# Will this change to a Trainium2 kernel pass its check?

The kernel runs 3 model parts in a row (whispd, granmoe, helium) on the 8 cores of one Trainium2 chip. It is written with Tile and Bass and kept as a source tree under src/, which a build step joins into one file. The check builds it, runs it in the instruction-level simulator with the race detector on, and compares the outputs with a reference. The source before the change passes.

## The change

~~~diff
--- a/src/granmoe/loads.py
+++ b/src/granmoe/loads.py
@@ -5,9 +5,8 @@
     rows = [(k.t.moe_gain_in[:, s : s + n], gain[f : f + 128 * n].rearrange("(p c) -> p c", c=n)) for s, f, n in BLOCKS]
     return rows + [(k.t.gates[:], k.ins["granmoe_gates"][:, :])]
 GATES = {
-    (0, "wg"): [("kv.in1", 8)],
-    (0, "wd"): [(f"heads2.{g}", 4) for g in range(4)],
-    (1, "wd"): [(f"y0.{r}", 2) for r in range(6)],
+    (1, "wg"): [*((f"heads2.{g}", 4) for g in range(4)), ("heads2.left", 16)],
+    (2, "wg"): [(f"y0.{r}", 2) for r in range(6)],
 }
 def weights(k):
     out = []
--- a/src/schedule.py
+++ b/src/schedule.py
@@ -8,72 +8,72 @@
 from src.helium import tokens as helium_tokens
 from src.whispd import cross_attn, cross_kv, cross_q, handover, loads, mlp, norms, out_proj, qkv, self_attn
 def emit(k):
-    every = loads.weights(k) + granmoe_loads.weights(k) + helium_loads.weights(k)
+    first, second = loads.weights(k)
+    every = first + second + granmoe_loads.weights(k) + helium_loads.weights(k)
     index = {load.name: i for i, load in enumerate(every)}
-    enter(k, every)
+    enter(k, every, len(first))
     whispd(k, index)
     granmoe(k, index)
     helium(k, index)
     settle(k)
-def enter(k, every):
+def enter(k, every, n):
     vectors.fetch(k, k.act, "gain", loads.group(k, "gain"))
     stream.issue(k, every[:1], 0)
+    vectors.fetch(k, k.sp, "kv", loads.group(k, "kv"))
+    stream.issue(k, every[1:n], 1)
     vectors.fetch(k, k.sp, "qkv", loads.group(k, "qkv"))
-    stream.issue(k, every[1:], 1)
+    stream.issue(k, every[n:], n)
     tables.logs(k)
     k.locate()
     consts.emit(k)
     exchange.meet(k)
-    for name in ("kv", "cross", "mlp"):
+    for name in ("cross", "mlp"):
         vectors.fetch(k, k.pool, name, loads.group(k, name))
     vectors.fetch(k, k.pool, "granmoe", granmoe_loads.vectors(k))
     vectors.fetch(k, k.pool, "helium", helium_loads.vectors(k))
+def source_tile(k, i, index):
+    cross_kv.keys(k, i, index)
+    cross_kv.values(k, i, index)
+    if i < cross_kv.OWN - 1:
+        cross_kv.turned(k, i + 1, index)
+        cross_kv.lifted(k, i + 1)
 def whispd(k, index):
     t = k.t
     k.pe.wait_ge(k.sem("consts.pool"), 1)
-    warm.spin(k, 46)
-    qkv.seed(k)
+    warm.spin(k, 36)
     norms.enter(k, index)
-    qkv.emit(k, index)
     cross_kv.turned(k, 0, index)
     cross_kv.lifted(k, 0)
+    source_tile(k, 0, index)
+    norms.turn_in(k)
+    cross_kv.copies(k, 0)
+    for i in (1, 2, 3):
+        source_tile(k, i, index)
+        cross_kv.copies(k, i)
+    cross_kv.piece(k, 0)
+    qkv.seed(k)
+    qkv.emit(k, index)
     self_attn.scores(k)
     self_attn.maxima(k)
-    cross_kv.keys(k, 0, index)
+    cross_kv.keys(k, 4, index)
     self_attn.shift(k)
-    cross_kv.values(k, 0, index)
+    cross_kv.values(k, 4, index)
     self_attn.mix(k)
-    cross_kv.turned(k, 1, index)
-    cross_kv.lifted(k, 1)
+    cross_kv.turned(k, 5, index)
     self_attn.turned(k)
     out_proj.gather(k, "heads", t.mix_t, t.mix_all, ("self.dve", 5))
-    cross_kv.copies(k, 0)
-    out_proj.seed_x(k, index)
-    for i in (1, 2):
-        cross_kv.keys(k, i, index)
-        cross_kv.values(k, i, index)
-        cross_kv.copies(k, i)
-        cross_kv.turned(k, i + 1, index)
-        cross_kv.lifted(k, i + 1)
-    cross_kv.turned(k, 4, index)
-    cross_kv.lifted(k, 4)
-    norms.other_gains(k)
-    cross_q.seed(k)
-    out_proj.project(k, "heads", index, "wo", t.mix_all)
-    for i in (3, 4):
-        cross_kv.keys(k, i, index)
-        cross_kv.values(k, i, index)
-    norms.before_cross(k)
-    cross_kv.copies(k, 3)
-    cross_kv.piece(k, 0)
-    cross_kv.turned(k, 5, index)
-    cross_q.emit(k, index)
     cross_kv.lifted(k, 5)
     cross_kv.copies(k, 4)
-    cross_kv.keys(k, 5, index)
-    cross_kv.values(k, 5, index)
-    cross_kv.copies(k, 5, by_act=True)
+    out_proj.seed_x(k, index)
+    source_tile(k, 5, index)
+    cross_kv.copies(k, 5)
     cross_kv.piece(k, 1)
+    cross_q.seed(k)
+    warm.spin(k, 16)
+    norms.other_gains(k)
+    out_proj.project(k, "heads", index, "wo", t.mix_all)
+    norms.before_cross(k)
+    cross_q.emit(k, index)
     out_proj.seed_bias(k)
     cross_attn.emit(k)
     cross_attn.finish(k)
--- a/src/whispd/cross_kv.py
+++ b/src/whispd/cross_kv.py
@@ -20,9 +20,7 @@
     t, ps, mem_t = k.t, k.ps[5 + i % 2], k.t.mem_t[:, i % 2]
     if i == 0:
         need(k, k.pe, index, "wck.0")
-        wait(k, k.pe, ("qkv.dve", 2), ("vec.kv", 48))
-    if i == 1:
-        wait(k, k.pe, ("self.dve", 4))
+        wait(k, k.pe, ("vec.kv", 32), ("consts.dve", 2))
     wait(k, k.pe, ("kv.out", max(3 * i - 3, 0)), ("kv.mem_t", i + 1))
     for n, (out, cols) in enumerate(pair_and_third(ps, 128)):
         row(k.pe, out, t.rows[0:1, B_CK + cols.start : B_CK + cols.stop], t.ones[0:1, 0:128], opens=n == 0)
--- a/src/whispd/cross_q.py
+++ b/src/whispd/cross_q.py
@@ -5,7 +5,7 @@
 from src.whispd.config import B_CQ, E
 from src.whispd.qkv import pair_and_third
 def seed(k):
-    wait(k, k.pe, ("vec.cross", 48))
+    wait(k, k.pe, ("vec.cross", 64))
     for i, (out, cols) in enumerate(pair_and_third(k.ps[4], 96)):
         row(k.pe, out, k.t.rows[0:1, B_CQ + cols.start : B_CQ + cols.stop], k.t.ones[0:1, 0:96], opens=i == 0)
 def emit(k, index):
--- a/src/whispd/loads.py
+++ b/src/whispd/loads.py
@@ -11,8 +11,8 @@
 GROUPS = {
     "gain": ("g_a", "b_a"),
     "qkv": ("b_q", "b_k", "b_v"),
-    "kv": ("b_ck", "b_cv", "b_o"),
-    "cross": ("g_c", "b_c", "b_cq"),
+    "kv": ("b_ck", "b_cv"),
+    "cross": ("b_o", "g_c", "b_c", "b_cq"),
     "mlp": ("b_co", "g_m", "b_m", "b_up", "b_down"),
 }
 def group(k, name):
@@ -24,19 +24,22 @@
     mem = k.ins["whispd_mem"].rearrange("(i p) d -> p i d", p=128)
     down = k.ins["whispd_w_down"].rearrange("(m p) n -> p m n", p=128)
     mem = [Load(f"mem.{i}", k.t.mem[:, 3 * i : 3 * i + 3, :], mem[:, 3 * i : 3 * i + 3, :]) for i in range(2)]
-    return [
+    first = [
         Load("x", k.t.x[:], k.ins["whispd_x"].rearrange("(p r) d -> r p d", p=2)),
-        *_rows(k, "wq", "w_q"),
-        *_rows(k, "wk", "w_k"),
-        *_rows(k, "wv", "w_v"),
         mem[0],
         *_rows(k, "wck", "w_ck"),
         *_rows(k, "wcv", "w_cv"),
         mem[1],
+    ]
+    heads = (*((f"heads.{g}", 4) for g in range(4)), ("heads.left", 16))
+    return first, [
+        *_rows(k, "wq", "w_q"),
+        *_rows(k, "wk", "w_k"),
+        *_rows(k, "wv", "w_v"),
         *_rows(k, "wo", "w_o", 2),
         *_rows(k, "wcq", "w_cq"),
-        *_rows(k, "wco", "w_co", 2),
-        *_rows(k, "wup", "w_up", 2, tuple((f"heads.{g}", 4) for g in range(4))),
+        *_rows(k, "wco", "w_co", 2, heads),
+        *_rows(k, "wup", "w_up", 2),
         *[Load(f"wdown.{i}", k.t.wdown[:, 3 * i : 3 * i + 3, :], down[:, 3 * i : 3 * i + 3, :]) for i in range(2)],
     ]
 
--- a/src/whispd/norms.py
+++ b/src/whispd/norms.py
@@ -15,10 +15,12 @@
     k.dve.tensor_copy(out=t.gains[:, 0:12], in_=t.gains_in[:, 0:12]).then_inc(k.sem("gains.dve"), 1)
     k.dve.wait_ge(k.sem("gains.dve"), 1)
     k.act.wait_ge(k.sem("gains.dve"), 1)
+def turn_in(k):
+    t = k.t
     ready = [[("ln_a.dve", 8 + 2 * i), ("consts.pool", 1)] for i in range(2)]
     prenorm.transposed(k, "ln_a", 2, _of(k, c.GAIN_A), _of(k, c.BIAS_A), 2, t.h_t, ready)
 def other_gains(k):
-    wait(k, k.dve, ("vec.cross", 48), ("vec.mlp", 80))
+    wait(k, k.dve, ("vec.cross", 64), ("vec.mlp", 80))
     k.dve.tensor_copy(out=k.t.gains[:, 12:36], in_=k.t.gains_in[:, 12:36]).then_inc(k.sem("gains.dve"), 1)
     k.dve.wait_ge(k.sem("gains.dve"), 2)
     k.act.wait_ge(k.sem("gains.dve"), 2)
--- a/src/whispd/out_proj.py
+++ b/src/whispd/out_proj.py
@@ -7,7 +7,7 @@
 HALVES = ((0, 0, 512), (1, 512, 768))
 def seed_x(k, index):
     need(k, k.pe, index, "x")
-    wait(k, k.pe, ("vec.kv", 48))
+    wait(k, k.pe, ("vec.cross", 64))
     x = k.t.x[:].rearrange("q p d -> q (p d)")
     for bank, lo, hi in HALVES:
         out = k.ps[bank][0:ROWS, 0 : hi - lo]
--- a/src/whispd/qkv.py
+++ b/src/whispd/qkv.py
@@ -1,33 +1,29 @@
 from src.common.kinds import ds
 from src.common.matmul import chain, row
 from src.common.order import wait
-from src.common.prenorm import ORDER, ready
 from src.common.stream import need
 from src.whispd.config import B_K, B_Q, B_V, E, ROWS
 def pair_and_third(bank, n):
     return ((bank[:, 0:n], slice(0, 2 * E)), (bank[0:E, n : 2 * n], slice(2 * E, 3 * E)))
 def seed(k):
     t, ps = k.t, k.ps
-    wait(k, k.pe, ("vec.qkv", 48), ("consts.dve", 2))
-    for bank, first in ((4, B_Q), (5, B_K)):
+    wait(k, k.pe, ("vec.qkv", 48), ("consts.dve", 2), ("ln_a.lo", 3), ("ln_a.hi", 3))
+    for bank, first in ((4, B_Q), (2, B_K)):
         for i, (out, cols) in enumerate(pair_and_third(ps[bank], 192)):
             row(k.pe, out, t.rows[0:1, first + cols.start : first + cols.stop], t.ones[0:1, 0:192], opens=i == 0)
     for j in range(2):
-        row(k.pe, ps[6][0:ROWS, j * 192 : j * 192 + 192], t.ones[0:1, 0:96], t.rows[0:1, B_V : B_V + 192], opens=j == 0)
+        row(k.pe, ps[3][0:ROWS, j * 192 : j * 192 + 192], t.ones[0:1, 0:96], t.rows[0:1, B_V : B_V + 192], opens=j == 0)
 def emit(k, index):
     t, ps, pe = k.t, k.ps, k.pe
     done = k.sem("qkv.pe")
-    for bank, name in ((4, "wq"), (5, "wk")):
+    for bank, name in ((4, "wq"), (2, "wk")):
         need(k, pe, index, name + ".0")
         for out, cols in pair_and_third(ps[bank], 192):
-            for c in ORDER:
-                if bank == 4 and cols.start == 0:
-                    ready(k, pe, "ln_a", c)
-                last = chain(pe, out, [(getattr(t, name)[:, c, cols], t.h_t[:, c, :])])
+            last = chain(pe, out, [(getattr(t, name)[:, c, cols], t.h_t[:, c, :]) for c in range(6)])
         last.then_inc(done, 1)
     need(k, pe, index, "wv.0")
     for j in range(2):
-        last = chain(pe, ps[6][0:ROWS, j * 192 : j * 192 + 192], [(t.h_t[:, c, j * 96 : j * 96 + 96], t.wv[:, c, :]) for c in range(6)])
+        last = chain(pe, ps[3][0:ROWS, j * 192 : j * 192 + 192], [(t.h_t[:, c, j * 96 : j * 96 + 96], t.wv[:, c, :]) for c in range(6)])
     last.then_inc(done, 1)
     copies(k)
 def copies(k):
@@ -38,8 +34,8 @@
     k.act.copy(out=t.queries[0:E, 0:3:2, :], in_=both[:, :, mine]).then_inc(act, 1)
     k.act.copy(out=t.queries[0:E, 1, :], in_=ps[4][E : 2 * E, mine]).then_inc(act, 1)
     k.dve.wait_ge(k.sem("qkv.pe"), 2)
-    k.dve.tensor_copy(out=t.keys[0:E, 0:3:2, :], in_=ps[5][0:E, 0:384].rearrange("e (h r) -> e h r", h=2)).then_inc(dve, 1)
-    k.dve.tensor_copy(out=t.keys[0:E, 1, :], in_=ps[5][E : 2 * E, 0:192]).then_inc(dve, 1)
+    k.dve.tensor_copy(out=t.keys[0:E, 0:3:2, :], in_=ps[2][0:E, 0:384].rearrange("e (h r) -> e h r", h=2)).then_inc(dve, 1)
+    k.dve.tensor_copy(out=t.keys[0:E, 1, :], in_=ps[2][E : 2 * E, 0:192]).then_inc(dve, 1)
     k.act.wait_ge(k.sem("qkv.pe"), 3)
-    k.act.copy(out=t.values[:, :, :, 0:E], in_=ps[6][0:ROWS, 0:384].rearrange("r (j h e) -> r j h e", j=2, h=3)).then_inc(act, 1)
+    k.act.copy(out=t.values[:, :, :, 0:E], in_=ps[3][0:ROWS, 0:384].rearrange("r (j h e) -> r j h e", j=2, h=3)).then_inc(act, 1)
 
--- a/src/whispd/self_attn.py
+++ b/src/whispd/self_attn.py
@@ -4,12 +4,12 @@
 from src.common.order import wait
 from src.common.transpose import turn
 from src.whispd.config import E, HEADS, ROWS, SCALE, WIDE
-SHIFTED = (4, 3)
+SHIFTED = (4, 2)
 def scores(k):
     t, ps, pe = k.t, k.ps, k.pe
     ident = t.ident[0:ROWS, 0:ROWS]
     wait(k, pe, ("consts.pool", 5), ("qkv.act", 2), ("qkv.dve", 2))
-    for bank, heads in ((2, (0, 1)), (3, (2,))):
+    for bank, heads in ((4, (0, 1)), (2, (2,))):
         n = len(heads)
         wide = t.mask[:, ds(k.at.pe_mask, 192)].rearrange("q (o r) -> q o r", o=1).broadcast_to([ROWS, n, 192])
         chain(pe, ps[bank][0:ROWS, 0 : n * 192].rearrange("q (h r) -> q h r", h=n), [(ident, wide)], opens=True)
@@ -20,15 +20,15 @@
     t, ps, pe = k.t, k.ps, k.pe
     done, dve = k.sem("self.pe"), k.sem("self.dve")
     k.dve.wait_ge(done, 1)
-    softmax.negated_max(k.dve, t.neg[:, 0:2], ps[2][0:ROWS, 0:384].rearrange("q (h r) -> q h r", h=2)).then_inc(dve, 1)
+    softmax.negated_max(k.dve, t.neg[:, 0:2], ps[4][0:ROWS, 0:384].rearrange("q (h r) -> q h r", h=2)).then_inc(dve, 1)
     k.dve.wait_ge(done, 2)
-    softmax.negated_max(k.dve, t.neg[:, 2:3], ps[3][0:ROWS, 0:192]).then_inc(dve, 1)
+    softmax.negated_max(k.dve, t.neg[:, 2:3], ps[2][0:ROWS, 0:192]).then_inc(dve, 1)
     wait(k, pe, ("qkv.act", 3), ("self.dve", 2))
     for h in range(HEADS):
-        last = softmax.max_row(pe, ps[6][E : E + 1, h * 96 : h * 96 + 96], t.neg[:, h : h + 1], t.ident)
+        last = softmax.max_row(pe, ps[3][E : E + 1, h * 96 : h * 96 + 96], t.neg[:, h : h + 1], t.ident)
     last.then_inc(done, 1)
     k.act.wait_ge(done, 3)
-    k.act.copy(out=t.queries[E : E + 1], in_=ps[6][E : E + 1, 0:288].rearrange("e (h q) -> e h q", h=3)).then_inc(k.sem("self.act"), 1)
+    k.act.copy(out=t.queries[E : E + 1], in_=ps[3][E : E + 1, 0:288].rearrange("e (h q) -> e h q", h=3)).then_inc(k.sem("self.act"), 1)
 def shift(k):
     t, ps, pe = k.t, k.ps, k.pe
     done = k.sem("self.pe")
@@ -50,15 +50,15 @@
     for j in range(2):
         wait(k, pe, ("self.act", 2 + j))
         for h in range(HEADS):
-            last = chain(pe, ps[6][0:ROWS, h * WIDE : h * WIDE + WIDE], [(t.probs[:, j, h * 96 : h * 96 + 96], t.values[:, j, h, :])], opens=j == 0 and h == 0)
+            last = chain(pe, ps[3][0:ROWS, h * WIDE : h * WIDE + WIDE], [(t.probs[:, j, h * 96 : h * 96 + 96], t.values[:, j, h, :])], opens=j == 0 and h == 0)
     last.then_inc(done, 1)
     k.dve.wait_ge(done, 6)
-    mixed = ps[6][0:ROWS, 0 : HEADS * WIDE].rearrange("q (h e) -> q h e", h=HEADS)
+    mixed = ps[3][0:ROWS, 0 : HEADS * WIDE].rearrange("q (h e) -> q h e", h=HEADS)
     softmax.divide(k.dve, t.mixed[:].rearrange("q (h e) -> q h e", h=HEADS), mixed, t.inverse[:], k.sem("self.dve"), 2)
 def turned(k):
     t, done = k.t, k.sem("self.pe")
     wait(k, k.pe, ("self.dve", 4))
-    turn(k.pe, [(k.pb[2][0:32, j * 96 : j * 96 + 96], t.mixed[:, j:192:6]) for j in range(6)], t.ident).then_inc(done, 1)
+    turn(k.pe, [(k.pb[4][0:32, j * 96 : j * 96 + 96], t.mixed[:, j:192:6]) for j in range(6)], t.ident).then_inc(done, 1)
     k.dve.wait_ge(done, 7)
-    k.dve.tensor_copy(out=t.mix_t[:], in_=k.pb[2][0:32, 0:576]).then_inc(k.sem("self.dve"), 1)
+    k.dve.tensor_copy(out=t.mix_t[:], in_=k.pb[4][0:32, 0:576]).then_inc(k.sem("self.dve"), 1)
 
~~~

## Review

The diff reorders whispd in src/schedule.py so that tiles 0 to 3 of cross_kv run before qkv, and it drops two waits in src/whispd/cross_kv.py, on qkv.dve and self.dve. From that hunk: which PSUM banks, tiles and semaphores do turned, lifted, keys, values, copies and piece use, and on which engine?

~~~text
$ cat -n src/whispd/cross_kv.py | sed -n '1,80p'
1	from src.common import exchange
2	from src.common.matmul import chain, row
3	from src.common.order import wait
4	from src.common.stream import need
5	from src.common.transpose import turn
6	from src.whispd.config import B_CK, B_CV, E, HEADS
7	from src.whispd.qkv import pair_and_third
8	OWN = 6
9	PIECES = ((0, 4), (4, 6))
10	def turned(k, i, index):
11	    t = k.t
12	    need(k, k.pe, index, f"mem.{i // 3}")
13	    wait(k, k.pe, ("kv.mem_t", i))
14	    turn(k.pe, [(k.pb[7][:, c * 128 : c * 128 + 128], t.mem[:, i, c:768:6]) for c in range(6)], t.ident).then_inc(k.sem("kv.turned"), 1)
15	def lifted(k, i):
16	    t = k.t
17	    wait(k, k.act, ("kv.turned", i + 1), ("kv.pe", max(i - 1, 0)))
18	    k.act.copy(out=t.mem_t[:, i % 2], in_=k.pb[7][:, 0:768].rearrange("p (c r) -> p c r", c=6)).then_inc(k.sem("kv.mem_t"), 1)
19	def keys(k, i, index):
20	    t, ps, mem_t = k.t, k.ps[5 + i % 2], k.t.mem_t[:, i % 2]
21	    if i == 0:
22	        need(k, k.pe, index, "wck.0")
23	        wait(k, k.pe, ("qkv.dve", 2), ("vec.kv", 48))
24	    if i == 1:
25	        wait(k, k.pe, ("self.dve", 4))
26	    wait(k, k.pe, ("kv.out", max(3 * i - 3, 0)), ("kv.mem_t", i + 1))
27	    for n, (out, cols) in enumerate(pair_and_third(ps, 128)):
28	        row(k.pe, out, t.rows[0:1, B_CK + cols.start : B_CK + cols.stop], t.ones[0:1, 0:128], opens=n == 0)
29	        chain(k.pe, out, [(t.wck[:, c, cols], mem_t[:, c, :]) for c in range(6)])
30	def values(k, i, index):
31	    t, ps, mem_t = k.t, k.ps[5 + i % 2], k.t.mem_t[:, i % 2]
32	    if i == 0:
33	        need(k, k.pe, index, "wcv.0")
34	    row(k.pe, ps[:, 256:448], t.ones[0:1, 0:128], t.rows[0:1, B_CV : B_CV + 192])
35	    chain(k.pe, ps[:, 256:448], [(mem_t[:, c, :], t.wcv[:, c, :]) for c in range(6)]).then_inc(k.sem("kv.pe"), 1)
36	def copies(k, i, by_act=False):
37	    t, ps, out = k.t, k.ps[5 + i % 2], k.sem("kv.out")
38	    engine, copy = (k.act, k.act.copy) if by_act else (k.dve, k.dve.tensor_copy)
39	    wait(k, engine, ("kv.pe", i + 1), ("kv.out", 3 * i))
40	    copy(out=t.keys_c[0:E, i, 0:3:2, :], in_=ps[0:E, 0:256].rearrange("e (h r) -> e h r", h=2)).then_inc(out, 1)
41	    copy(out=t.keys_c[0:E, i, 1, :], in_=ps[E : 2 * E, 0:128]).then_inc(out, 1)
42	    copy(out=t.values_c[:, i, :, 0:E], in_=ps[:, 256:448].rearrange("r (h e) -> r h e", h=HEADS)).then_inc(out, 1)
43	def piece(k, n):
44	    t, (lo, hi) = k.t, PIECES[n]
45	    wait(k, k.pool, ("kv.out", 3 * hi))
46	    flat = lambda ap: ap.rearrange("p i h e -> p (i h e)")
47	    exchange.across_halves(k, f"kv.in{n}", [
48	        (flat(t.keys_c[0:E, OWN + lo : OWN + hi]), flat(t.keys_c[0:E, lo:hi])),
49	        (flat(t.values_c[:, OWN + lo : OWN + hi]), flat(t.values_c[:, lo:hi])),
50	    ])
~~~

The lines show turned and lifted on pb[7], keys and values on ps[5] and ps[6], and mem_t guarded by kv.pe. Hazards to settle: tiles that share SBUF with wq, mem, h_t, mem_t or keys_c, bank aliasing of pb and ps, and pool, Act and SP queue order. Following k.t.mem from loads in the diff: where are these tiles placed?

~~~text
$ grep -rnE '"(mem|mem_t|wq|wk|wv|wck|wcv|wo|wco|wup|h_t|keys_c|values_c|x|wg|wd|queries|gates|mixed)"|heads2?\.left|\.pb\b *=|\.ps\b *=|class .*Arena|"heads2?"|across_halves' src
src/schedule.py:49:    out_proj.gather(k, "heads", t.mix_t, t.mix_all, ("self.dve", 5))
src/schedule.py:62:    out_proj.project(k, "heads", index, "wo", t.mix_all)
src/schedule.py:80:    out_proj.gather(k, "heads2", t.mix_t2, t.mix_all2, ("cross.mix_t", 1))
src/schedule.py:84:    out_proj.project(k, "heads2", index, "wco", t.mix_all2)
src/schedule.py:125:    sent = {"meet": 16, "heads": 16, "kv.in0": 8, "kv.in1": 8, "heads2": 16, "slices": 16, "x2_in": 16, "x2": 16, "y1_in": 16, "mix_h": 16, "y1": 8}
src/common/exchange.py:17:def across_halves(k, name, moves):
src/common/context.py:9:        self.ps, self.pb = arena.banks(psum)
src/whispd/cross_kv.py:47:    exchange.across_halves(k, f"kv.in{n}", [
src/whispd/plan.py:5:    ("wq", [128, 6, 192], BF16),
src/whispd/plan.py:6:    ("wk", [128, 6, 192], BF16),
src/whispd/plan.py:7:    ("wv", [128, 6, 192], BF16),
src/whispd/plan.py:8:    ("mem", [128, 6, 768], BF16),
src/whispd/plan.py:9:    ("wck", [128, 6, 192], BF16),
src/whispd/plan.py:10:    ("wcv", [128, 6, 192], BF16),
src/whispd/plan.py:11:    ("wo", [128, 6, 768], BF16),
src/whispd/plan.py:13:    ("wco", [128, 6, 768], BF16),
src/whispd/plan.py:14:    ("wup", [128, 6, 768], BF16),
src/whispd/plan.py:23:    ("x", [96, 2, 768], BF16),
src/whispd/plan.py:25:    ("h_t", [128, 6, 192], BF16),
src/whispd/plan.py:33:    ("queries", [65, 3, 96], BF16),
src/whispd/plan.py:37:    ("mixed", [96, 192], BF16),
src/whispd/plan.py:41:    ("keys_c", [65, 12, 3, 128], BF16),
src/whispd/plan.py:42:    ("values_c", [128, 12, 3, 65], BF16),
src/whispd/plan.py:43:    ("mem_t", [128, 2, 6, 128], BF16),
src/whispd/plan.py:50:OVER_X, _ = lay("state", AT["x"], [("probs_c", [128, 3, 12, 96], BF16)])
src/whispd/plan.py:51:OVER_PROBS, _ = lay("state", AT["x"], [("quarter_x", [96, 768], F32)])
src/whispd/plan.py:52:OVER_KEYS, _ = lay("state", AT["keys_c"], [
src/whispd/plan.py:56:OWN, OVER_END = lay("state", AT["keys_c"] + 7680, [("own", [24, 768], BF16)])
src/whispd/plan.py:58:assert OVER_END <= AT["values_c"]
src/whispd/plan.py:59:OVER_MEM, _ = lay("state", AT["mem_t"] + 1536, [("y0_rest", [64, 768], BF16)])
src/whispd/out_proj.py:9:    need(k, k.pe, index, "x")
src/whispd/loads.py:28:        Load("x", k.t.x[:], k.ins["whispd_x"].rearrange("(p r) d -> r p d", p=2)),
src/whispd/loads.py:29:        *_rows(k, "wq", "w_q"),
src/whispd/loads.py:30:        *_rows(k, "wk", "w_k"),
src/whispd/loads.py:31:        *_rows(k, "wv", "w_v"),
src/whispd/loads.py:33:        *_rows(k, "wck", "w_ck"),
src/whispd/loads.py:34:        *_rows(k, "wcv", "w_cv"),
src/whispd/loads.py:36:        *_rows(k, "wo", "w_o", 2),
src/whispd/loads.py:38:        *_rows(k, "wco", "w_co", 2),
src/whispd/loads.py:39:        *_rows(k, "wup", "w_up", 2, tuple((f"heads.{g}", 4) for g in range(4))),
(59 lines in all)
~~~

The grep showed src/whispd/plan.py placing whispd tiles, with OVER_X, OVER_KEYS, OVER_MEM and OWN laid over others; the bank aliases come from arena.banks in src/common/context.py line 9. Which offsets and sizes do wq, wk, wv, mem, wck, wcv, wo, wup, h_t and the overlays have here?

~~~text
$ cat -n src/whispd/plan.py | sed -n '1,66p'
1	from src.common import plan as shared
2	from src.common.arena import lay
3	from src.common.kinds import BF16, F32
4	STREAM, _ = lay("stream", 0, [
5	    ("wq", [128, 6, 192], BF16),
6	    ("wk", [128, 6, 192], BF16),
7	    ("wv", [128, 6, 192], BF16),
8	    ("mem", [128, 6, 768], BF16),
9	    ("wck", [128, 6, 192], BF16),
10	    ("wcv", [128, 6, 192], BF16),
11	    ("wo", [128, 6, 768], BF16),
12	    ("wcq", [128, 6, 192], BF16),
13	    ("wco", [128, 6, 768], BF16),
14	    ("wup", [128, 6, 768], BF16),
15	    ("wdown", [128, 6, 768], BF16),
16	])
17	CONSTS, CONSTS_END = lay("consts", shared.END, [
18	    ("rows", [1, 4224], BF16),
19	    ("gains_in", [128, 36], BF16),
20	    ("gains", [128, 36], F32),
21	])
22	STATE, STATE_END = lay("state", 0, [
23	    ("x", [96, 2, 768], BF16),
24	    ("xn", [96, 2, 768], BF16),
25	    ("h_t", [128, 6, 192], BF16),
26	    ("ln_stats", [96, 2, 2, 6], F32),
27	    ("ln_mean", [96, 2, 2], F32),
28	    ("ln_rstd", [96, 2], F32),
29	    ("ln_shift", [96, 1], F32),
30	    ("neg", [96, 3], BF16),
31	    ("neg9", [96, 9], F32),
32	    ("inverse", [96, 3], F32),
33	    ("queries", [65, 3, 96], BF16),
34	    ("keys", [65, 3, 192], BF16),
35	    ("values", [96, 2, 3, 65], BF16),
36	    ("probs", [96, 2, 288], BF16),
37	    ("mixed", [96, 192], BF16),
38	    ("mix_t", [32, 576], BF16),
39	    ("mix_all", [128, 6, 96], BF16),
40	    ("queries_c", [65, 3, 96], BF16),
41	    ("keys_c", [65, 12, 3, 128], BF16),
42	    ("values_c", [128, 12, 3, 65], BF16),
43	    ("mem_t", [128, 2, 6, 128], BF16),
44	    ("mix_t2", [32, 576], BF16),
45	    ("mix_all2", [128, 6, 96], BF16),
46	    ("slices", [96, 768], BF16),
47	    ("y0", [128, 768], BF16),
48	])
49	AT = {name: at for name, _, _, _, at in STATE}
50	OVER_X, _ = lay("state", AT["x"], [("probs_c", [128, 3, 12, 96], BF16)])
51	OVER_PROBS, _ = lay("state", AT["x"], [("quarter_x", [96, 768], F32)])
52	OVER_KEYS, _ = lay("state", AT["keys_c"], [
53	    ("hid_t", [128, 6, 96], BF16),
54	    ("part", [96, 768], BF16),
55	])
56	OWN, OVER_END = lay("state", AT["keys_c"] + 7680, [("own", [24, 768], BF16)])
57	AT |= {name: at for name, _, _, _, at in OVER_KEYS}
58	assert OVER_END <= AT["values_c"]
59	OVER_MEM, _ = lay("state", AT["mem_t"] + 1536, [("y0_rest", [64, 768], BF16)])
60	PLACES = STREAM + CONSTS + STATE + OWN + OVER_MEM + OVER_X + OVER_PROBS + OVER_KEYS
~~~

The diff names banks as k.ps and k.pb, and the grep pointed to arena.banks, set in src/common/context.py line 9. In which way do ps and pb share a bank?

~~~text
$ cat -n src/common/arena.py | sed -n '1,60p'
1	import math
2	from types import SimpleNamespace
3	from concourse import mybir
4	from src.common.kinds import BF16, F32, width
5	FIRST, END = 16512, 229344
6	REGIONS = {}
7	_at = 0
8	for _name, _size in (("stream", 61440), ("experts", 98304), ("consts", 12800), ("state", 40288)):
9	    REGIONS[_name] = (_at, _size)
10	    _at += _size
11	assert FIRST + _at <= END, FIRST + _at
12	def lay(region, start, rows):
13	    out, at = [], start
14	    for name, shape, dtype in rows:
15	        size = math.prod(shape[1:]) * width(dtype)
16	        out.append((name, shape, dtype, region, at))
17	        at += -(-size // 32) * 32
18	    assert at <= REGIONS[region][1], (region, start, at)
19	    return out, at
20	def place(nc, placings):
21	    t = SimpleNamespace()
22	    for name, shape, dtype, region, at in placings:
23	        tensor = nc.alloc_sbuf_tensor_at(name, list(shape), dtype, offset=FIRST + REGIONS[region][0] + at)
24	        setattr(t, name, tensor)
25	    return t
26	def banks(psum):
27	    wide = psum[:, :].bitcast(BF16)
28	    f32 = [psum[:, 512 * b : 512 * (b + 1)] for b in range(8)]
29	    b16 = [wide[:, 1024 * b : 1024 * (b + 1)] for b in range(8)]
30	    return f32, b16
31	def slab(nc):
32	    return (
33	        nc.sbuf_tensor("slab", [128, END - FIRST], mybir.dt.uint8),
34	        nc.psum_tensor("banks", [128, 8 * 512], F32),
35	    )
~~~

The lines put stream tiles at wq 0, mem 6912, wo 20736, wco 32256 in steps of their sizes, with an experts region of 98304 bytes after a stream region of 61440; ps[b] and pb[b] are the same bank. The diff moves GATES in src/granmoe/loads.py: which loads carry gates there, and into which tiles?

~~~text
$ cat -n src/granmoe/loads.py | sed -n '1,50p'
1	from src.common.stream import Load
2	from src.granmoe.config import BLOCKS, EXPERTS
3	def vectors(k):
4	    gain = k.ins["granmoe_g_m"]
5	    rows = [(k.t.moe_gain_in[:, s : s + n], gain[f : f + 128 * n].rearrange("(p c) -> p c", c=n)) for s, f, n in BLOCKS]
6	    return rows + [(k.t.gates[:], k.ins["granmoe_gates"][:, :])]
7	GATES = {
8	    (0, "wg"): [("kv.in1", 8)],
9	    (0, "wd"): [(f"heads2.{g}", 4) for g in range(4)],
10	    (1, "wd"): [(f"y0.{r}", 2) for r in range(6)],
11	}
12	def weights(k):
13	    out = []
14	    for e in range(EXPERTS):
15	        for short, name in (("wg", "gate"), ("wu", "up")):
16	            src, dst = k.ins["granmoe_w_" + name], getattr(k.t, f"{short}{e}")
17	            for s, f, n in BLOCKS:
18	                after = GATES.get((e, short), ()) if s == 0 else ()
19	                out.append(Load(f"{short}{e}.{s}", dst[:, s : s + n, :], src[e, f : f + 128 * n, :].rearrange("(p c) n -> p c n", c=n), after))
20	        out.append(Load(f"wd{e}", getattr(k.t, f"wd{e}")[:], k.ins["granmoe_w_down"][e].rearrange("(p c) n -> p c n", c=4), GATES.get((e, "wd"), ())))
21	    return out
~~~

Loads go to tiles wg, wu and wd per expert in that order, and the change moves gates from wg0, wd0 and wd1 to wg1 and wg2. From lines 15 and 20: in which region and at which offset do the expert tiles lie?

~~~text
$ grep -rnE 'lay\(|"w[gud]\{?|f"w[gud]|"stream"|"experts"|EXPERTS =|EXPERTS\)|BLOCKS =|def (issue|need|gather|across_halves|settle|transposed)|\.left|alloc_semaphore|def sem' src
src/schedule.py:123:def settle(k):
src/schedule.py:126:    exchange.left(k, k.pool, *sent.items())
src/schedule.py:127:    exchange.left_by_some(k, "y0", 16, handover.READERS)
src/schedule.py:128:    exchange.left_by_some(k, "y0_rest", 8, handover.OTHERS)
src/schedule.py:130:    exchange.left(k, k.pool, ("y2", 8))
src/common/arena.py:8:for _name, _size in (("stream", 61440), ("experts", 98304), ("consts", 12800), ("state", 40288)):
src/common/arena.py:12:def lay(region, start, rows):
src/common/stream.py:7:def issue(k, loads, first):
src/common/stream.py:14:def need(k, engine, index, name):
src/common/plan.py:3:PLACES, END = lay("consts", 0, [
src/common/exchange.py:5:    k.pool.remote_sem_update_broadcast(k.sem("meet"), k.sem("meet.left"), replica_group_size=8)
src/common/exchange.py:6:def gather(k, name, out, src, pattern, **sizes):
src/common/exchange.py:7:    return k.pool.remote_dma_broadcast_einops(out, src, k.sem(name), k.sem(name + ".left"), repeat=pattern, sizes=sizes or None)
src/common/exchange.py:9:    return k.pool.remote_dma_broadcast_einops(out, src, k.sem(name), k.sem(name + ".left"), rearrange=pattern, sizes=sizes or None)
src/common/exchange.py:16:        k.pool.remote_dma_fused(sends, local_sem=k.sem(name + ".left"))
src/common/exchange.py:17:def across_halves(k, name, moves):
src/common/exchange.py:20:        k.pool.remote_dma_fused(sends, local_sem=k.sem(name + ".left"))
src/common/exchange.py:25:            k.pool.remote_dma_fused(sends, local_sem=k.sem(name + ".left"))
src/common/exchange.py:30:            k.pool.remote_dma_fused(sends, local_sem=k.sem(name + ".left"))
src/common/exchange.py:38:        engine.wait_ge(k.sem(name + ".left"), count)
src/common/context.py:11:    def sem(self, name):
src/common/context.py:13:            self._sems[name] = self.tc.alloc_semaphore(name, fresh=True)
src/common/prenorm.py:35:def transposed(k, name, m, gain, bias, bank, out, ready_at):
src/whispd/mlp.py:20:        need(k, k.pe, index, f"wup.{i}")
src/whispd/mlp.py:28:    exchange.left(k, k.act, ("kv.in0", 8), ("kv.in1", 8))
src/whispd/mlp.py:39:        need(k, k.pe, index, f"wdown.{i}")
src/whispd/plan.py:4:STREAM, _ = lay("stream", 0, [
src/whispd/plan.py:14:    ("wup", [128, 6, 768], BF16),
src/whispd/plan.py:15:    ("wdown", [128, 6, 768], BF16),
src/whispd/plan.py:17:CONSTS, CONSTS_END = lay("consts", shared.END, [
src/whispd/plan.py:22:STATE, STATE_END = lay("state", 0, [
src/whispd/plan.py:50:OVER_X, _ = lay("state", AT["x"], [("probs_c", [128, 3, 12, 96], BF16)])
src/whispd/plan.py:51:OVER_PROBS, _ = lay("state", AT["x"], [("quarter_x", [96, 768], F32)])
src/whispd/plan.py:52:OVER_KEYS, _ = lay("state", AT["keys_c"], [
src/whispd/plan.py:56:OWN, OVER_END = lay("state", AT["keys_c"] + 7680, [("own", [24, 768], BF16)])
src/whispd/plan.py:59:OVER_MEM, _ = lay("state", AT["mem_t"] + 1536, [("y0_rest", [64, 768], BF16)])
src/whispd/out_proj.py:20:def gather(k, name, src, out, after):
src/whispd/loads.py:39:        *_rows(k, "wup", "w_up", 2, tuple((f"heads.{g}", 4) for g in range(4))),
src/whispd/loads.py:40:        *[Load(f"wdown.{i}", k.t.wdown[:, 3 * i : 3 * i + 3, :], down[:, 3 * i : 3 * i + 3, :]) for i in range(2)],
src/granmoe/experts.py:16:        for w, bank, done, used in (("wg", 4, "moe.g", "moe.silu"), ("wu", 6, "moe.u", "moe.hid")):
(61 lines in all)
~~~

The list showed 40 of 61 lines and no placing of expert tiles, so that stays open. src/common/stream.py line 7 holds issue. Narrowed to the granmoe folder: at which region and offset do expert tiles lie, and who reads them?

~~~text
$ grep -rnE 'lay\(|f"w|\("w|"stream"|"experts"|EXPERTS|SLOT|need\(' src/granmoe
src/granmoe/experts.py:8:from src.granmoe.config import EXPERTS
src/granmoe/experts.py:16:        for w, bank, done, used in (("wg", 4, "moe.g", "moe.silu"), ("wu", 6, "moe.u", "moe.hid")):
src/granmoe/experts.py:20:                need(k, k.pe, index, f"{w}{e}.{BLOCK[slot]}")
src/granmoe/experts.py:41:    need(k, k.pe, index, f"wd{e}")
src/granmoe/experts.py:44:        last = chain(k.pe, k.ps[n][:, :], [(t.hidden_t[:, e % 2, c, :], getattr(t, f"wd{e}")[:, c, 512 * n : 512 * n + 512]) for c in range(4)], opens=e == 0)
src/granmoe/experts.py:45:        if e == EXPERTS - 1:
src/granmoe/experts.py:51:    for e in range(1, EXPERTS):
src/granmoe/experts.py:58:    turned(k, EXPERTS - 1)
src/granmoe/experts.py:59:    down(k, EXPERTS - 1, index)
src/granmoe/config.py:1:EXPERTS, TOKENS, D, F = 4, 128, 1024, 512
src/granmoe/plan.py:4:EXPERTS, _ = lay("experts", 0, [(f"{n}{e}", [128, 4, 1024] if n == "wd" else [128, 8, 512], BF16) for e in range(4) for n in ("wg", "wu", "wd")])
src/granmoe/plan.py:5:CONSTS, CONSTS_END = lay("consts", before.CONSTS_END, [
src/granmoe/plan.py:14:LOW, LOW_END = lay("state", 0, [
src/granmoe/plan.py:22:HIGH, HIGH_END = lay("state", before.AT["keys_c"], [
src/granmoe/plan.py:28:FAR, FAR_END = lay("state", before.AT["values_c"], [
src/granmoe/plan.py:34:PLACES = EXPERTS + CONSTS + LOW + HIGH + FAR
src/granmoe/loads.py:2:from src.granmoe.config import BLOCKS, EXPERTS
src/granmoe/loads.py:14:    for e in range(EXPERTS):
src/granmoe/loads.py:15:        for short, name in (("wg", "gate"), ("wu", "up")):
src/granmoe/loads.py:20:        out.append(Load(f"wd{e}", getattr(k.t, f"wd{e}")[:], k.ins["granmoe_w_down"][e].rearrange("(p c) n -> p c n", c=4), GATES.get((e, "wd"), ())))
~~~

The grep put the granmoe expert tiles in the experts region from 0; it did not show the helium weights, which stay open. New suspect: self_attn.turned now has DVE copying mix_t out of pb[4], and cross_q.seed fills ps[4]. Does seed_x, on PE between the two in the new schedule, wait for self.dve 5, or only gather?

~~~text
$ cat -n src/whispd/out_proj.py | sed -n '1,50p'
1	from src.common import exchange
2	from src.common.kinds import ds
3	from src.common.matmul import chain, row
4	from src.common.order import wait
5	from src.common.stream import need
6	from src.whispd.config import B_CO, B_O, ROWS
7	HALVES = ((0, 0, 512), (1, 512, 768))
8	def seed_x(k, index):
9	    need(k, k.pe, index, "x")
10	    wait(k, k.pe, ("vec.kv", 48))
11	    x = k.t.x[:].rearrange("q p d -> q (p d)")
12	    for bank, lo, hi in HALVES:
13	        out = k.ps[bank][0:ROWS, 0 : hi - lo]
14	        chain(k.pe, out, [(k.t.ident[0:ROWS, 0:ROWS], x[:, ds(k.at.pe_half + lo, hi - lo)])], opens=True)
15	        row(k.pe, out, k.t.ones[0:1, 0:96], k.t.rows[0:1, B_O + lo : B_O + hi])
16	def seed_bias(k):
17	    wait(k, k.pe, ("vec.mlp", 80), ("ln_c.dve", 5), ("ln_c.act", 3))
18	    for bank, lo, hi in HALVES:
19	        row(k.pe, k.ps[bank][0:ROWS, 0 : hi - lo], k.t.ones[0:1, 0:96], k.t.rows[0:1, B_CO + lo : B_CO + hi])
20	def gather(k, name, src, out, after):
21	    wait(k, k.pool, after)
22	    exchange.within_half(k, name, lambda g, member: (out[32 * g : 32 * g + 32].rearrange("p j q -> p (j q)"), src[:]))
23	def project(k, name, index, weights, mixed):
24	    w = getattr(k.t, weights)
25	    for i in range(2):
26	        need(k, k.pe, index, f"{weights}.{i}")
27	    exchange.landed_by_each(k, k.pe, name, 4, 4)
28	    for bank, lo, hi in HALVES:
29	        chain(k.pe, k.ps[bank][0:ROWS, 0 : hi - lo], [(mixed[:, j, :], w[:, j, lo:hi]) for j in range(6)]).then_inc(k.sem(name + ".pe"), 1)
30	def residual(k, name):
31	    return [(k.ps[bank][0:ROWS, 0 : hi - lo], lo, [(name + ".pe", bank + 1)]) for bank, lo, hi in HALVES]
~~~

Not seed_x: lines 9 and 10 wait for x and vec.kv (vec.cross after the diff), while self.dve 5 goes to gather on Pool. Still open: hidden waits in wait, need, row, turn, spin and fetch from these imports, the banks of prenorm.transposed, and the meaning of .left. Which lines of src/common wait or write PSUM?

~~~text
$ grep -rnE '^def |wait\(|wait_ge|then_inc|matmul\(|transpose\(|k\.p[sb]\[' src/common
src/common/transpose.py:1:def turn(pe, blocks, ident):
src/common/transpose.py:5:        last = pe.transpose(out, src, ident[0:rows, 0:rows])
src/common/warm.py:1:def spin(k, count, bank=7):
src/common/warm.py:3:        k.pe.matmul(k.ps[bank][:, 0:128], lhsT=k.t.ident[:], rhs=k.t.ident[:], start=True, stop=True, skip_group_check=True)
src/common/arena.py:12:def lay(region, start, rows):
src/common/arena.py:20:def place(nc, placings):
src/common/arena.py:26:def banks(psum):
src/common/arena.py:31:def slab(nc):
src/common/stream.py:5:def slot(k, i):
src/common/stream.py:7:def issue(k, loads, first):
src/common/stream.py:10:            k.sp.wait_ge(k.sem(name), count)
src/common/stream.py:12:            k.sp.wait_ge(slot(k, i), 16 * (i // RING))
src/common/stream.py:13:        k.sp.dma_start(out=load.dst, in_=load.src).then_inc(slot(k, i), 16)
src/common/stream.py:14:def need(k, engine, index, name):
src/common/stream.py:16:    engine.wait_ge(slot(k, i), 16 * (i // RING + 1))
src/common/tables.py:1:def logs(k):
src/common/tables.py:3:def gelu(k):
src/common/tables.py:5:def silu(k):
src/common/kinds.py:14:def width(dtype):
src/common/order.py:1:def wait(k, engine, *conditions):
src/common/order.py:3:        engine.wait_ge(k.sem(name), count)
src/common/routes.py:4:def arms(k):
src/common/routes.py:7:def quarter(member):
src/common/routes.py:9:def eighth(rank, to):
src/common/routes.py:12:def transfer(arm, to, engines, moves, landed):
src/common/consts.py:4:def emit(k):
src/common/consts.py:11:    dve.memset(t.mask_t[:, 2, :], HIDDEN).then_inc(d, 1)
src/common/consts.py:14:    dve.memset(t.ones[:], 1.0).then_inc(d, 1)
src/common/consts.py:16:    dve.memset(t.values_c[:, 0:6, :, 64], 1.0).then_inc(d, 1)
src/common/consts.py:17:    wait(k, pool, ("consts.dve", 1))
src/common/consts.py:19:        wait(k, pool, ("consts.pool", step))
src/common/consts.py:21:        pool.affine_select(out=out, in_=out, compare_op=op, fill=fill, base=0, pattern=[[-sign, n]], channel_multiplier=sign).then_inc(p, 1)
src/common/consts.py:23:        wait(k, pool, ("consts.pool", step))
src/common/consts.py:24:        pool.memset(out, 1.0).then_inc(p, 1)
src/common/consts.py:25:def emit_folds(k):
src/common/consts.py:30:            dve.tensor_reduce(out=out[:], in_=copies, axis=FREE, op=ADD).then_inc(d, 1)
src/common/consts.py:31:        dve.tensor_tensor(out=t.batch[:], in0=t.ident[0:64, 0:24], in1=t.ident[0:64, 32:56], op=ADD).then_inc(d, 1)
src/common/vectors.py:1:def fetch(k, engine, group, rows):
src/common/vectors.py:3:        engine.dma_start(out=out, in_=src).then_inc(k.sem(f"vec.{group}"), 16)
src/common/vectors.py:4:def by_partition(vector, chunks):
(104 lines in all)
~~~

order.py line 3, stream.py line 16 and warm.py line 3 show bare waits and a matmul into bank 7; the grep of src/common showed 40 of 104 lines, so prenorm stays open. From the self_attn hunk: which semaphores do PE, Act and DVE await from shift to turned, and does any of them carry self.dve 5 back to PE?

~~~text
$ cat -n src/whispd/self_attn.py | sed -n '7,64p'
7	SHIFTED = (4, 3)
8	def scores(k):
9	    t, ps, pe = k.t, k.ps, k.pe
10	    ident = t.ident[0:ROWS, 0:ROWS]
11	    wait(k, pe, ("consts.pool", 5), ("qkv.act", 2), ("qkv.dve", 2))
12	    for bank, heads in ((2, (0, 1)), (3, (2,))):
13	        n = len(heads)
14	        wide = t.mask[:, ds(k.at.pe_mask, 192)].rearrange("q (o r) -> q o r", o=1).broadcast_to([ROWS, n, 192])
15	        chain(pe, ps[bank][0:ROWS, 0 : n * 192].rearrange("q (h r) -> q h r", h=n), [(ident, wide)], opens=True)
16	        for i, h in enumerate(heads):
17	            last = chain(pe, ps[bank][0:ROWS, i * 192 : i * 192 + 192], [(t.queries[0:E, h, :], t.keys[0:E, h, :])])
18	        last.then_inc(k.sem("self.pe"), 1)
19	def maxima(k):
20	    t, ps, pe = k.t, k.ps, k.pe
21	    done, dve = k.sem("self.pe"), k.sem("self.dve")
22	    k.dve.wait_ge(done, 1)
23	    softmax.negated_max(k.dve, t.neg[:, 0:2], ps[2][0:ROWS, 0:384].rearrange("q (h r) -> q h r", h=2)).then_inc(dve, 1)
24	    k.dve.wait_ge(done, 2)
25	    softmax.negated_max(k.dve, t.neg[:, 2:3], ps[3][0:ROWS, 0:192]).then_inc(dve, 1)
26	    wait(k, pe, ("qkv.act", 3), ("self.dve", 2))
27	    for h in range(HEADS):
28	        last = softmax.max_row(pe, ps[6][E : E + 1, h * 96 : h * 96 + 96], t.neg[:, h : h + 1], t.ident)
29	    last.then_inc(done, 1)
30	    k.act.wait_ge(done, 3)
31	    k.act.copy(out=t.queries[E : E + 1], in_=ps[6][E : E + 1, 0:288].rearrange("e (h q) -> e h q", h=3)).then_inc(k.sem("self.act"), 1)
32	def shift(k):
33	    t, ps, pe = k.t, k.ps, k.pe
34	    done = k.sem("self.pe")
35	    strip = t.mask_t[:].rearrange("r j q -> r (j q)")
36	    for j, bank in enumerate(SHIFTED):
37	        hidden = strip[:, ds(k.at.pe_mask + 96 * j, 96)].rearrange("r (o q) -> r o q", o=1).broadcast_to([ROWS, HEADS, 96])
38	        chain(pe, ps[bank][0:ROWS, 0:288].rearrange("r (h q) -> r h q", h=3), [(t.ident[0:ROWS, 0:ROWS], hidden)], opens=True)
39	    wait(k, pe, ("self.act", 1))
40	    for j, bank in enumerate(SHIFTED):
41	        for h in range(HEADS):
42	            last = chain(pe, ps[bank][0:ROWS, h * 96 : h * 96 + 96], [(t.keys[:, h, j * 96 : j * 96 + 96], t.queries[:, h, :])])
43	        last.then_inc(done, 1)
44	        k.act.wait_ge(done, 4 + j)
45	        softmax.weights(k.act, t.probs[:, j, :], ps[bank][0:ROWS, 0:288], SCALE).then_inc(k.sem("self.act"), 1)
46	def mix(k):
47	    t, ps, pe = k.t, k.ps, k.pe
48	    done = k.sem("self.pe")
49	    wait(k, pe, ("consts.dve", 3))
50	    for j in range(2):
51	        wait(k, pe, ("self.act", 2 + j))
52	        for h in range(HEADS):
53	            last = chain(pe, ps[6][0:ROWS, h * WIDE : h * WIDE + WIDE], [(t.probs[:, j, h * 96 : h * 96 + 96], t.values[:, j, h, :])], opens=j == 0 and h == 0)
54	    last.then_inc(done, 1)
55	    k.dve.wait_ge(done, 6)
56	    mixed = ps[6][0:ROWS, 0 : HEADS * WIDE].rearrange("q (h e) -> q h e", h=HEADS)
57	    softmax.divide(k.dve, t.mixed[:].rearrange("q (h e) -> q h e", h=HEADS), mixed, t.inverse[:], k.sem("self.dve"), 2)
58	def turned(k):
59	    t, done = k.t, k.sem("self.pe")
60	    wait(k, k.pe, ("self.dve", 4))
61	    turn(k.pe, [(k.pb[2][0:32, j * 96 : j * 96 + 96], t.mixed[:, j:192:6]) for j in range(6)], t.ident).then_inc(done, 1)
62	    k.dve.wait_ge(done, 7)
63	    k.dve.tensor_copy(out=t.mix_t[:], in_=k.pb[2][0:32, 0:576]).then_inc(k.sem("self.dve"), 1)
~~~

No: PE waits self.dve 4 at line 60 and Act waits self.pe; the copy at line 63 raises self.dve to 5, and nothing there returns it to PE. From that line: over the whole of src, who waits on self.dve or on kv.out, and who uses vec.kv, vec.cross or ps[4]?

~~~text
$ grep -rnE 'self\.dve|kv\.out|kv\.mem_t|vec\.(kv|cross)|p[sb]\[4\]' src
src/schedule.py:49:    out_proj.gather(k, "heads", t.mix_t, t.mix_all, ("self.dve", 5))
src/common/context.py:7:        self.pe, self.act, self.dve, self.pool, self.sp = nc.tensor, nc.scalar, nc.vector, nc.gpsimd, nc.sync
src/whispd/cross_attn.py:15:        wait(k, k.pe, ("cq.act", 2), ("kv.out", 12))
src/whispd/cross_attn.py:17:        wait(k, k.pe, ("kv.out", 18))
src/whispd/cross_attn.py:37:    wait(k, k.pe, ("cross.exp", u - 1) if u >= 2 else ("kv.mem_t", 6))
src/whispd/cross_q.py:8:    wait(k, k.pe, ("vec.cross", 48))
src/whispd/cross_q.py:9:    for i, (out, cols) in enumerate(pair_and_third(k.ps[4], 96)):
src/whispd/cross_q.py:12:    t, ps = k.t, k.ps[4]
src/whispd/cross_kv.py:13:    wait(k, k.pe, ("kv.mem_t", i))
src/whispd/cross_kv.py:18:    k.act.copy(out=t.mem_t[:, i % 2], in_=k.pb[7][:, 0:768].rearrange("p (c r) -> p c r", c=6)).then_inc(k.sem("kv.mem_t"), 1)
src/whispd/cross_kv.py:23:        wait(k, k.pe, ("qkv.dve", 2), ("vec.kv", 48))
src/whispd/cross_kv.py:25:        wait(k, k.pe, ("self.dve", 4))
src/whispd/cross_kv.py:26:    wait(k, k.pe, ("kv.out", max(3 * i - 3, 0)), ("kv.mem_t", i + 1))
src/whispd/cross_kv.py:37:    t, ps, out = k.t, k.ps[5 + i % 2], k.sem("kv.out")
src/whispd/cross_kv.py:39:    wait(k, engine, ("kv.pe", i + 1), ("kv.out", 3 * i))
src/whispd/cross_kv.py:45:    wait(k, k.pool, ("kv.out", 3 * hi))
src/whispd/self_attn.py:21:    done, dve = k.sem("self.pe"), k.sem("self.dve")
src/whispd/self_attn.py:26:    wait(k, pe, ("qkv.act", 3), ("self.dve", 2))
src/whispd/self_attn.py:57:    softmax.divide(k.dve, t.mixed[:].rearrange("q (h e) -> q h e", h=HEADS), mixed, t.inverse[:], k.sem("self.dve"), 2)
src/whispd/self_attn.py:60:    wait(k, k.pe, ("self.dve", 4))
src/whispd/self_attn.py:63:    k.dve.tensor_copy(out=t.mix_t[:], in_=k.pb[2][0:32, 0:576]).then_inc(k.sem("self.dve"), 1)
src/whispd/out_proj.py:10:    wait(k, k.pe, ("vec.kv", 48))
src/whispd/qkv.py:37:    both = ps[4][0:E, 0:384].rearrange("e (h q) -> e h q", h=2)
src/whispd/qkv.py:39:    k.act.copy(out=t.queries[0:E, 1, :], in_=ps[4][E : 2 * E, mine]).then_inc(act, 1)
src/whispd/norms.py:21:    wait(k, k.dve, ("vec.cross", 48), ("vec.mlp", 80))
src/helium/attend.py:37:    out = k.ps[4][0:PAIRS, 0:E]
src/helium/qkv.py:11:        last = pe.matmul(k.ps[4][0:B, :], lhsT=t.h_h[:, c, :], rhs=t.wqkv[:, c, :], start=c == 0, stop=c == CHUNKS - 1, skip_group_check=True)
src/helium/qkv.py:15:    k.dve.tensor_scalar(out=t.qkv[:], in0=k.ps[4][0:B, :], scalar1=t.hel_rstd[:, 0:1], scalar2=None, op0=MUL).then_inc(k.sem("hel.dve"), 1)
~~~

The whole list has gather (schedule line 49) as the waiter on self.dve 5, and cross_q line 8 waits for vec.cross before writing ps[4]; the PE wait for kv.out 18 stands later, in cross_attn line 17. Still open: the new PE wait in qkv.seed for ln_a.lo 3 and ln_a.hi 3. Does prenorm.transposed reach both counts, and in which banks?

~~~text
$ cat -n src/common/prenorm.py | sed -n '1,65p'
1	from src.common.kinds import ADD, FN, MUL, SUB
2	from src.common.order import wait
3	from src.common.transpose import turn
4	EPS = 1e-5
5	def statistics(k, name, tiles):
6	    t, d = k.t, k.sem(name + ".dve")
7	    for i, tile in enumerate(tiles):
8	        for j, (src, _, waits) in enumerate(tile):
9	            wait(k, k.dve, *waits)
10	            k.dve.bn_stats(out=t.ln_stats[:, i, j, :], in_=src).then_inc(d, 1)
11	        k.dve.wait_ge(d, 3 * i + 2)
12	        k.dve.bn_aggr(out=t.ln_mean[:, i, :], in_=t.ln_stats[:, i].rearrange("p a b -> p (a b)")).then_inc(d, 1)
13	        rstd(k, name, i)
14	def rstd(k, name, i):
15	    t, a = k.t, k.sem(name + ".act")
16	    wait(k, k.act, (name + ".dve", 3 * i + 3))
17	    k.act.activation(out=t.ln_rstd[:, i : i + 1], in_=t.ln_mean[:, i, 1:2], func=FN.Ln, bias=EPS).then_inc(a, 1)
18	    k.act.wait_ge(a, 2 * i + 1)
19	    k.act.activation(out=t.ln_rstd[:, i : i + 1], in_=t.ln_rstd[:, i : i + 1], func=FN.Exp, scale=-0.5).then_inc(a, 1)
20	def normalize(k, name, tiles):
21	    t, d = k.t, k.sem(name + ".dve")
22	    for i, tile in enumerate(tiles):
23	        k.dve.wait_ge(k.sem(name + ".act"), 2 * i + 2)
24	        for src, first, _ in tile:
25	            xn = t.xn[:, i, first : first + src.shape[-1]]
26	            k.dve.tensor_scalar(out=xn, in0=src, scalar1=t.ln_mean[:, i, 0:1], scalar2=t.ln_rstd[:, i : i + 1], op0=SUB, op1=MUL).then_inc(d, 1)
27	def normalize_banks(k, name, tile):
28	    t, d = k.t, k.sem(name + ".dve")
29	    (one, _, _), (two, first, _) = tile
30	    k.dve.wait_ge(k.sem(name + ".act"), 2)
31	    k.dve.scalar_tensor_tensor(out=t.ln_shift[:], in0=t.ln_mean[:, 0, 0:1], scalar=-1.0, in1=t.ln_rstd[:, 0:1], op0=MUL, op1=MUL).then_inc(d, 1)
32	    k.dve.tensor_scalar(out=t.xn[:, 0, 0:first], in0=one, scalar1=t.ln_mean[:, 0, 0:1], scalar2=t.ln_rstd[:, 0:1], op0=SUB, op1=MUL).then_inc(d, 1)
33	    wait(k, k.act, (name + ".dve", 4))
34	    k.act.activation(out=t.xn[:, 0, first:768], in_=two, func=FN.Identity, scale=t.ln_rstd[:, 0:1], bias=t.ln_shift[:, 0:1]).then_inc(k.sem(name + ".act"), 1)
35	def transposed(k, name, m, gain, bias, bank, out, ready_at):
36	    t, rows = k.t, 96 * m
37	    for i in range(m):
38	        wait(k, k.pe, *ready_at[i])
39	        for part in (0, 1):
40	            dst = k.pb[bank + part]
41	            last = turn(k.pe, [(dst[:, c * rows + i * 96 : c * rows + i * 96 + 96], t.xn[:, i, 3 * part + c : 768 : 6]) for c in range(3)], t.ident)
42	            if i == m - 1:
43	                last.then_inc(k.sem(name + ".pe"), 1)
44	    k.dve.wait_ge(k.sem(name + ".pe"), 1)
45	    for c in range(3):
46	        src = k.pb[bank][:, c * rows : (c + 1) * rows]
47	        k.dve.tensor_scalar(out=out[:, c, :], in0=src, scalar1=gain[:, c : c + 1], scalar2=bias[:, c : c + 1], op0=MUL, op1=ADD).then_inc(k.sem(name + ".lo"), 1)
48	    k.act.wait_ge(k.sem(name + ".pe"), 2)
49	    for c in range(3, 6):
50	        src = k.pb[bank + 1][:, (c - 3) * rows : (c - 2) * rows]
51	        k.act.activation(out=out[:, c, :], in_=src, func=FN.Identity, scale=gain[:, c : c + 1], bias=bias[:, c : c + 1]).then_inc(k.sem(name + ".hi"), 1)
52	def residual(k, name, tile, gain, bias, bank, out):
53	    statistics(k, name, [tile])
54	    normalize_banks(k, name, tile)
55	    transposed(k, name, 1, gain, bias, bank, out, [[(name + ".dve", 5), (name + ".act", 3)]])
56	ORDER = (0, 3, 1, 4, 2, 5)
57	def ready(k, engine, name, c):
58	    engine.wait_ge(k.sem(name + (".lo" if c < 3 else ".hi")), c % 3 + 1)
~~~

Yes, it reaches both: lines 45 to 51 raise ln_a.lo and ln_a.hi three times each, out of banks 2 and 3, so the new qkv.seed wait closes that reuse. The pb[4] copy against the ps[4] fill remains unordered on the lines read. Does the check report that pair?

## Verdict

1. The change runs tiles 0 to 3 of cross_kv before qkv, moves self-attention to banks 2, 3 and 4, and reorders loads and gates.
2. Closed: banks 2 and 3 after turn_in. qkv.seed waits for ln_a.lo 3 and ln_a.hi 3, which prenorm lines 45-51 reach. Scores, shift and mix reuse their banks behind qkv.act, qkv.dve, self.dve 2 and self.act.
3. Closed: bank 7. keys(5) waits for kv.mem_t 6 before spin. Expert tiles have their own region, so the moved granmoe gates guard no whispd bytes there.
4. Risk that weighs most: self_attn.turned now transposes into pb[4], and DVE copies pb[4][0:32, 0:576] to mix_t, raising self.dve to 5. Per arena lines 26-30, pb[4] and ps[4] are one bank. cross_q.seed then writes ps[4] from PE, columns 0:96 and 96:192.
5. Before, the copy read pb[2], so the seed did not meet it. Now the seed waits only for vec.cross 64. Between the two, PE waits in seed_x for x and vec.cross, and in keys(5) for kv.out 12 and kv.mem_t 6. kv.out 12 comes from copies(0..3), ahead of the mix_t copy on DVE; lifted(5) on Act waits for PE's turns and kv.pe. Self.dve 5 reaches gather on Pool; PE meets its result in project, after the seed.
6. Open: helium placements, queue stalls and the detector's PSUM handling were not read. Likely a data race on bank 4.

Forecast: data race.

## The check

~~~text
tile_stack_whispd_granmoe_helium.py: 45 modules, 1481 lines
E   concourse.bass_interp.WorkerRaceCondition: Worker process crashed during simulation: 1 (exit code 1), 2 (exit code 1), 3 (exit code 1), 4 (exit code 1), 5 (exit code 1), 6 (exit code 1), 7 (exit code 1), 8 (exit code 1)
E   Worker 1 raised bass_rust.PsumBankConflict: PSUM bank conflict (core 0): PE WRITE(banks) and the earlier DVE READ(banks) both use PSUM bank 4, partitions 0-31, and nothing orders them: the earlier instruction is DVE instruction #43 and engine PE is only synchronized with DVE instructions through #42. Two engines may not access one 2048-byte PSUM bank within the same 32-partition quadrant at the same time, reads included and whether or not their bytes overlap (here partitions 0-31 on DVE and 0-127 on PE): the bank is one single-ported RAM per partition and the hardware does not arbitrate. On trn2 the NEFF runs to completion and NRT reports TRAINIUM_NC_ERROR_TYPE_PSUM_COLLISION (NRT_EXEC_COMPLETED_WITH_ERR, code 1004), a colliding read can return corrupted data and a colliding Activation or DVE write is mostly dropped; measured for every pairing of a PE write, an Activation read or write and a DVE read or write in one block, clean across quadrants and across banks. Order the two with a semaphore wait, or put them on different banks. (neuron-cc's scheduler fences such pairs, in a pa
E   Prior Instruction I-1824 : DVE TensorCopy wait:S[self.pe]>=7 out=[dt.bfloat16@timed_kernel/mix_t_133_set:[[576, 32], [1, 576]]] in=[dt.bfloat16@banks_set+4096:[[8192, 32], [1, 576]]]  update:S[self.dve]++1 layer=timed_kernel
E   Current Instruction I-3922 :  PE Matmult wait:S[vec.cross]>=64 out=[dt.float32@banks_set+2048:[[4096, 128], [1, 96]]] in=[dt.bfloat16@timed_kernel/ones_95_set:[[192, 1], [1, 96]], dt.bfloat16@timed_kernel/rows_115_set+576:[[4224, 1], [1, 128]]] start_tensor_calc=True stop_tensor_calc=True tile_size=(32, 128) tile_position=(0, 0)  layer=timed_kernel
E   Prior READ AP: PhysicalAccessPattern(ap=[[8192, 32], [1, 576]], offset=4096, dtype=dt.bfloat16, dynamic_ap_info=None, memref='banks', memsetref='banks_set', shape_register=None, bass_ap=None)
E   Current WRITE AP: PhysicalAccessPattern(ap=[[4096, 128], [1, 96]], offset=2048, dtype=dt.float32, dynamic_ap_info=None, memref='banks', memsetref='banks_set', shape_register=None, bass_ap=None)
E   Prior Instruction Traceback:
E     File "test_sim_stack_whispd_granmoe_helium.py", line 1161, in test_tile_stack_whispd_granmoe_helium
E       _rtest()
E     File "test_sim_stack_whispd_granmoe_helium.py", line 867, in test_tile_stack_whispd_granmoe_helium
E       _ret = tile_stack_whispd_granmoe_helium_kernel(tc, ins, outs)
E     File "src/main.py:19, in tile_stack_whispd_granmoe_helium_kernel
E       schedule__emit(k)
E     File "src/schedule.py:15, in schedule__emit
E       schedule__whispd(k, index)
E     File "src/schedule.py:63, in schedule__whispd
E       whispd_self_attn__turned(k)
E     File "src/whispd/self_attn.py:63, in whispd_self_attn__turned
E       k.dve.tensor_copy(out=t.mix_t[:], in_=k.pb[4][0:32, 0:576]).then_inc(k.sem("self.dve"), 1)
E   Current Instruction Traceback:
E     File "test_sim_stack_whispd_granmoe_helium.py", line 1161, in test_tile_stack_whispd_granmoe_helium
E       _rtest()
E     File "test_sim_stack_whispd_granmoe_helium.py", line 867, in test_tile_stack_whispd_granmoe_helium
E       _ret = tile_stack_whispd_granmoe_helium_kernel(tc, ins, outs)
E     File "src/main.py:19, in tile_stack_whispd_granmoe_helium_kernel
E       schedule__emit(k)
E     File "src/schedule.py:15, in schedule__emit
E       schedule__whispd(k, index)
E     File "src/schedule.py:71, in schedule__whispd
E       whispd_cross_q__seed(k)
E     File "src/whispd/cross_q.py:10, in whispd_cross_q__seed
E       common_matmul__row(k.pe, out, k.t.rows[0:1, whispd_config__B_CQ + cols.start : whispd_config__B_CQ + cols.stop], k.t.ones[0:1, 0:96], opens=i == 0)
E     File "src/common/matmul.py:7, in common_matmul__row
E       return common_matmul__chain(pe, out, [(ones, bias)], opens)
E     File "src/common/matmul.py:4, in common_matmul__chain
E       last = pe.matmul(out, lhsT=lhs_t, rhs=rhs, start=opens and i == 0, stop=i == len(pairs) - 1, skip_group_check=True)
E   (The other workers' errors are in this exception's `raised`, and on stderr.)
1 failed
~~~

## Finding the cause

Yes: the check names PE writing bank 4 in cross_q.seed, unordered with the DVE copy at src/whispd/self_attn.py line 63. The fix seems to be a wait for self.dve 5. Cross_attn lines 15 and 37, printed earlier, wait for kv.out 12 and kv.mem_t 6: which banks does it write there, and would the moved copies still conflict?

~~~text
$ cat -n src/whispd/cross_attn.py | sed -n '1,60p'
1	from concourse import mybir
2	from src.common import exchange, softmax
3	from src.common.kinds import FREE
4	from src.common.matmul import chain
5	from src.common.order import wait
6	from src.common.transpose import turn
7	from src.whispd.config import E, HEADS, ROWS, SCALE, TILES, WIDE
8	ROUNDS = 3
9	RING = 3
10	SHIFTED = (5, 7)
11	def scores(k, n):
12	    t, (j, h) = k.t, divmod(n, HEADS)
13	    bank = k.ps[2 + n % RING]
14	    if n == 0:
15	        wait(k, k.pe, ("cq.act", 2), ("kv.out", 12))
16	    if j and not h:
17	        wait(k, k.pe, ("kv.out", 18))
18	        exchange.landed(k, k.pe, f"kv.in{j - 1}", 8)
19	    if n >= RING:
20	        wait(k, k.pe, ("cross.max", n - RING + 1))
21	    chain(k.pe, bank[0:ROWS, :].rearrange("q (i r) -> q i r", i=4), [(t.queries_c[0:E, h, :], t.keys_c[0:E, 4 * j : 4 * j + 4, h, :])], opens=True).then_inc(k.sem("cross.s"), 1)
22	    k.dve.wait_ge(k.sem("cross.s"), n + 1)
23	    softmax.negated_max(k.dve, t.neg9[:, ROUNDS * h + j : ROUNDS * h + j + 1], bank[0:ROWS, :]).then_inc(k.sem("cross.max"), 1)
24	    if j == ROUNDS - 1:
25	        k.dve.wait_ge(k.sem("cross.max"), n + h + 1)
26	        k.dve.tensor_reduce(out=t.neg[:, h : h + 1], in_=t.neg9[:, 3 * h : 3 * h + 3], axis=FREE, op=mybir.AluOpType.min).then_inc(k.sem("cross.max"), 1)
27	def max_row(k, h):
28	    t = k.t
29	    wait(k, k.pe, ("cross.max", 8 + 2 * h))
30	    src = k.ps[2 + h][E : E + 1, 0:96]
31	    softmax.max_row(k.pe, src, t.neg[:, h : h + 1], t.ident).then_inc(k.sem("cross.r"), 1)
32	    k.act.wait_ge(k.sem("cross.r"), h + 1)
33	    k.act.copy(out=t.queries_c[E : E + 1, h, :], in_=src).then_inc(k.sem("cross.row"), 1)
34	def shifted(k, h, j):
35	    t, u = k.t, ROUNDS * h + j
36	    bank = k.ps[SHIFTED[u % 2]]
37	    wait(k, k.pe, ("cross.exp", u - 1) if u >= 2 else ("kv.mem_t", 6))
38	    wait(k, k.pe, ("cross.row", h + 1))
39	    for i in range(4):
40	        last = k.pe.matmul(bank[:, i * 96 : i * 96 + 96], lhsT=t.keys_c[:, 4 * j + i, h, :], rhs=t.queries_c[:, h, :], start=i == 0, stop=True, skip_group_check=True)
41	    last.then_inc(k.sem("cross.st"), 1)
42	    k.act.wait_ge(k.sem("cross.st"), u + 1)
43	    out = t.probs_c[:, h, 4 * j : 4 * j + 4, :]
44	    softmax.weights(k.act, out, bank[:, 0:384].rearrange("r (i q) -> r i q", i=4), SCALE).then_inc(k.sem("cross.exp"), 1)
45	def mix(k, h):
46	    t = k.t
47	    for i in range(TILES):
48	        if i % 4 == 0:
49	            wait(k, k.pe, ("cross.exp", ROUNDS * h + i // 4 + 1))
50	        last = chain(k.pe, k.ps[6][0:ROWS, h * WIDE : h * WIDE + WIDE], [(t.probs_c[:, h, i, :], t.values_c[:, i, h, :])], opens=h == 0 and i == 0)
51	    if h == HEADS - 1:
52	        last.then_inc(k.sem("cross.pv"), 1)
53	def emit(k):
54	    for n in range(9):
55	        scores(k, n)
56	    max_row(k, 0)
57	    shifted(k, 0, 0)
58	    shifted(k, 0, 1)
59	    max_row(k, 1)
60	    shifted(k, 0, 2)
~~~

These lines show scores in banks 2 to 4 and shifted in banks 5 and 7, with scores ordered behind kv.out 12, then 18, before shifted starts, so the moved copies of tiles 4 and 5 are covered. What is left is bank 4: does one more PE wait, for self.dve 5, in cross_q.seed give a passing check?

The message names a PSUM bank conflict in bank 4: the DVE copy at src/whispd/self_attn.py line 63 reads pb[4][0:32, 0:576] into mix_t, and the PE matmul at src/whispd/cross_q.py line 10 writes ps[4] after a wait for vec.cross 64 alone. The copy raises self.dve to 5, and the PE engine has waited for self.dve 4 and kv.out 12 before the seed; kv.out 12 is met by the copies of tiles 0 to 3, which DVE runs before the mix_t copy. The diff's move from pb[2] to pb[4] in self_attn.turned put the copy in the seed's bank, and its new order put the copies of tiles 0 to 3 ahead of the mix_t copy, so that kv.out 12 does not cover it.

~~~diff
--- a/src/whispd/cross_q.py
+++ b/src/whispd/cross_q.py
@@ -5,7 +5,7 @@
 from src.whispd.config import B_CQ, E
 from src.whispd.qkv import pair_and_third
 def seed(k):
-    wait(k, k.pe, ("vec.cross", 64))
+    wait(k, k.pe, ("vec.cross", 64), ("self.dve", 5))
     for i, (out, cols) in enumerate(pair_and_third(k.ps[4], 96)):
         row(k.pe, out, k.t.rows[0:1, B_CQ + cols.start : B_CQ + cols.stop], k.t.ones[0:1, 0:96], opens=i == 0)
 def emit(k, index):
~~~

The check likely passes: the seed in bank 4 follows the mix_t copy, and self.dve reaches 5 from DVE, whose copy waits for self.pe 7 raised by PE before the seed, so no cycle arises. A further conflict elsewhere remains possible.

~~~text
tile_stack_whispd_granmoe_helium.py: 45 modules, 1481 lines
Relative error of output 0 in the simulator: 4.667e-03
Relative error of output 1 in the simulator: 5.052e-03
Relative error of output 2 in the simulator: 5.985e-03
1 passed
~~~

## Why

The change has `self_attn.turned` transpose into `pb[4]`; DVE copies `mix_t` from there and raises `self.dve` to 5. `cross_q.seed` then writes `ps[4]`, the same bank, from PE after a wait for `vec.cross` 64. PE's earlier waits do not cover the copy: `self.dve` 4 is reached before it, and `kv.out` 12 comes from `copies` 0 to 3, which now precede it on DVE. The check named the copy and the seed's matmul in a PSUM conflict on bank 4; with `self.dve` 5 added to the seed's wait, the one edit, it passed. The runs do not separate the bank move from the new order.

In these versions the `mix_t` copy and the `cross_q` seed held in separate banks, or in one bank with the seed waiting for `self.dve` 5, and failed in one bank without that wait.

Read before the verdict: src/whispd/cross_kv.py:1-80, src/whispd/plan.py:1-66, src/common/arena.py:1-60, src/granmoe/loads.py:1-50, src/whispd/out_proj.py:1-50, src/whispd/self_attn.py:7-64, src/common/prenorm.py:1-65.
